# Will this change to a Trainium2 kernel pass its check?

The kernel runs 4 model parts in a row (aimv2, gmlpb, mamba370, rnnt) on the 8 cores of one Trainium2 chip. It is written with Tile and Bass and kept as a source tree under src/, which a build step joins into one file. The check builds it, runs it in the instruction-level simulator with the race detector on, and compares the outputs with a reference. The source before the change passes.

## The change

~~~diff
--- a/src/aimv2/dense.py
+++ b/src/aimv2/dense.py
@@ -8,7 +8,7 @@
 from src.gmlpb.loads import constants
 from src.gmlpb.position import Turn, pad
 from src.mamba370 import weights
-ISSUE = {0: "rin1", 1: "down01", 2: "win1", 4: "win2", 5: "win0"}
+ISSUE = {1: "down01", 2: "win1", 4: "win2", 5: "win0"}
 def dense(k):
     nc = k.nc
     with section(k, "aimv2_dense"):
--- a/src/common/outputs.py
+++ b/src/common/outputs.py
@@ -27,7 +27,7 @@
         return gather(k, ("y1_all", 768, 512, _tokens(k["y1"], ABC)), ("y0_all", 768, 1024, _tokens(k["y0_0"], ABC)))
 def store_early(k, y1, y0):
     mark = k.nc.dram_tensor("mark", [1, 16], BF16)
-    with k.tc.issue_after(k.nc.sync.dma_start(out=mark[:, :], in_=k["recv5_1"][0:1, 0, 0:16]).ins):
+    with k.tc.issue_after(k.nc.sync.dma_start(out=mark[:, :], in_=k["recv5_1"][0:1, 0, 0, 0:16]).ins):
         store(k, k.outs[1], y1[:])
         store(k, k.outs[0][0:768, :], y0[:])
 def late(k):
--- a/src/common/vectors.py
+++ b/src/common/vectors.py
@@ -2,8 +2,8 @@
 from src.common.arena import CONST
 from src.common.dims import BF16, F32, SEQ
 from src.common.pe import flip, flip_out
-FIRST = {"gmlpb_g_a0": 0, "gmlpb_b_a0": 4, "mamba370_g_a": 8, "mamba370_g_o": 16, "taps": 32, "rnnt_g_m": 48, "rnnt_b_m": 52, "rnnt_b_mup": 56, "rnnt_b_in": 72, "rnnt_b_o": 84}
-ROWS = 88
+FIRST = {"gmlpb_g_a0": 0, "gmlpb_b_a0": 4, "mamba370_g_a": 8, "mamba370_g_o": 16, "taps": 18, "rnnt_g_m": 34, "rnnt_b_m": 38, "rnnt_b_mup": 42, "rnnt_b_in": 58, "rnnt_b_o": 70}
+ROWS = 74
 PLAN = {
     "rows": (CONST + 3488, [ROWS, 128], BF16),
     "cols": (CONST + 1280, [128, ROWS], F32),
--- a/src/gmlpb/dense_out.py
+++ b/src/gmlpb/dense_out.py
@@ -17,7 +17,7 @@
                     dve.hold(nc.tensor, dve(nc.vector.tensor_tensor(prod[:, 8 * q + core:8 * q + core + 4], k[f"recv3_{q}"][:, half], gate[:, q, half], ALU.mult)))
                     if q == core == 0:
                         dve.hold(nc.sync)
-                        k.stream.issue("rin0")
+                        k.stream.issue("down12")
                 u = 2 * core + q
                 nc.tensor.matmul(k.bank[5][0:ABC, :], prod[:, 8 * q + core, :], k[f"wout{u // 8}"][:, u % 8, :], start=u == 0, stop=False)
         row = slice(96, 97)
--- a/src/main.py
+++ b/src/main.py
@@ -18,6 +18,8 @@
         "mamba370_dt_bias": (EIGHT,),
         "mamba370_a_log": (EIGHT,),
         "mamba370_skip": (EIGHT,),
+        "mamba370_g_o": (EIGHT,),
+        "mamba370_w_o": (EIGHT, None),
         "rnnt_h0": (EIGHT, None),
     }
 def tile_stack_aimv2_gmlpb_mamba370_rnnt_kernel(tc, ins, outs):
--- a/src/mamba370/loads.py
+++ b/src/mamba370/loads.py
@@ -6,8 +6,8 @@
 def _pg(k):
     return [((ALL, ALL, slice(0, 256)), k.ins["mamba370_w_u"][:, 2048:2304].rearrange("(k p) n -> p k n", p=128)),
             ((ALL, ALL, slice(256, 260)), k.ins["mamba370_w_dt"].rearrange("(k p) n -> p k n", p=128))]
-def _out(n, h):
-    return lambda k: [(ALL, k.ins["mamba370_w_o"][1024 * h:1024 * h + 1024, 512 * n:512 * n + 512].rearrange("(k p) n -> p k n", p=128))]
+def _out(k):
+    return [(ALL, k.ins["mamba370_w_o"].rearrange("(f p) n -> p f n", p=128))]
 W_IN = [("wzv", [128, 2, 8, 256], _zv), ("wpg", [128, 8, 260], _pg), ("wf", [128, 4, 772], None)]
-W_OUT = [[(f"mwo{n}{h}", [128, 8, 512], _out(n, h)) for h in range(2)] for n in range(2)]
+W_OUT = [("mwo", [128, 2, 1024], _out)]
 
--- a/src/mamba370/mix.py
+++ b/src/mamba370/mix.py
@@ -45,9 +45,9 @@
         s.mark(f"R{h}", k.pe, last)
     def finish(self, f):
         k, s = self.k, self.s
-        send = k[f"send5_{f}"][:].rearrange("p c l -> p (c l)")
+        gated = k[f"gated{f}"][:].rearrange("p c l -> p (c l)")
         s.need(k.nc.vector, f"R{2 * f}", f"R{2 * f + 1}", f"Uz{f}")
-        for out, mix, gate in zip(cores(send), time(self.acc[f][:]), cores(k["zs"][:, f, :])):
+        for out, mix, gate in zip(cores(gated), time(self.acc[f][:]), cores(k["zs"][:, f, :])):
             last = k.nc.vector.tensor_tensor(out, mix, gate, ALU.mult)
         s.mark(f"F{f}", k.dve, last)
 
--- a/src/mamba370/own.py
+++ b/src/mamba370/own.py
@@ -1,8 +1,7 @@
-from src.common.dims import AB, ACT, ALU, BF16
+from src.common.dims import AB, ALU, BF16, CORES
 from src.common.pe import flip, flip_out, mm
 from src.common.norms import rstd
 from src.common.section import finished
-from src.common.vectors import column
 from src.mamba370.config import INNER
 def norm_in(k, ready, bank):
     nc, dve, act, y, st = k.nc, k.dve, k.act, k["y1"], k["mstats"]
@@ -13,78 +12,36 @@
     dve.hold(nc.tensor, c)
     view, c = flip(k, bank, k["hn"][:], AB, 4)
     return flip_out(k, k["send4"][:], view, c)
-def gains_out(k):
-    nc, g = k.nc, column(k, "mamba370_g_o", 16).rearrange("p (c f) -> p f c", f=2)
-    gained, squared = [], []
-    for f in range(2):
-        m = k[f"recv5_{f}"]
-        gained.append(k.dve(nc.vector.tensor_tensor(k["mg"][:, f], m[:], g[:, f].unsqueeze(2).to_broadcast([128, 8, AB]), ALU.mult)))
-        squared.append(k.act(nc.scalar.activation(k["sq"][:, f], m[:], ACT.Square)))
-    return gained, squared
 def turned(k, ready, bank):
     k.dve.hold(k.nc.tensor, ready)
     view, c = flip(k, bank, k["y1"][0:AB, :], AB, 4)
     k.pe.hold(k.nc.scalar, c)
     return k.act(k.nc.scalar.copy(k["y1T"][:], view))
-def sums(k, squared, bank):
-    nc, pe = k.nc, k.pe
-    k.act.hold(nc.tensor, squared)
-    for q in range(16):
-        last = nc.tensor.matmul(bank[:, 0:AB], k["ones"][:], k["sq"][:, q // 8, q % 8, :], start=q == 0, stop=q == 15)
-    c = pe(last)
-    finished(k, "sq", (k.act, squared), (pe, c))
-    return rstd(k, k["mrs"][:], bank[:, 0:AB], [(pe, c)], 1 / INNER)
-def _pair(bank):
-    return bank[:, 0:2 * AB].rearrange("p (t a) -> p t a", t=2)
-def w_out(k, gained, banks):
-    nc, pe = k.nc, k.pe
-    for f in range(2):
-        for t in range(4):
-            k.dve.hold(nc.tensor, gained[f])
-            k.stream.ready(nc.tensor, "mwo00", "mwo01")
-            for c in range(8):
-                tile = 2 * c + f
-                w = k[f"mwo0{tile // 8}"][:, tile % 8, 128 * t:128 * t + 128]
-                last = mm(k, _pair(banks[t // 2])[:, t % 2], w, k["mg"][:, f, c, :], f == t % 2 == c == 0, f == 1 and c == 7)
-            if f:
-                pe(last)
-            yield
-    for h in range(2):
-        k.stream.release(f"mwo0{h}", pe, pe.n)
-def rest_sums(k, bank):
-    k.stream.ready(k.nc.tensor, "mwo10", "mwo11")
-    for q in range(16):
-        tile = 2 * (q % 8) + q // 8
-        last = mm(k, bank[0:AB, :], k["mg"][:, q // 8, q % 8, :], k[f"mwo1{tile // 8}"][:, tile % 8, :], q == 0, q == 15)
-        if q == 15:
-            k.pe(last)
-            for h in range(2):
-                k.stream.release(f"mwo1{h}", k.pe, k.pe.n)
-        yield
-def rest_out(k, bank, count):
-    nc, dve, col = k.nc, k.dve, k["mcol"][0:AB, :]
-    dve(nc.vector.scalar_tensor_tensor(k["mdiag"][0:AB, :], k["mrs"][0:AB, :], 1.0, k["ident"][0:AB, 0:AB], ALU.mult, ALU.mult, accum_out=col))
+def scale(k, bank):
+    for c in range(CORES):
+        last = mm(k, bank[:, 0:AB], k["ones"][:], k["recv5_1"][:, c, 2, :], c == 0, c == CORES - 1)
+    return rstd(k, k["mrs"][:], bank[:, 0:AB], [(k.pe, k.pe(last))], 1 / INNER)
+def add_up(k, piece, bank):
+    out = _tiles(bank)[:, 2 * (piece % 2):2 * (piece % 2) + 2]
+    for c in range(CORES):
+        last = mm(k, out, k["ident"][:], k[f"recv5_{piece}"][:, c, 0:2, :], piece % 2 == c == 0, c == CORES - 1)
+    return k.pe(last)
+def _tiles(bank):
+    return bank[:, 0:4 * AB].rearrange("p (t a) -> p t a", t=4)
+def add(k, scale, bank, count, name):
+    nc, dve, part = k.nc, k.dve, k["mpart"]
+    k.act.hold(nc.vector, scale)
     k.pe.hold(nc.vector, count)
+    dve(nc.vector.tensor_tensor(part[:], _tiles(bank), k["mrs"][:].unsqueeze(1).to_broadcast([128, 4, AB]), ALU.mult))
     dve.hold(nc.vector)
-    finished(k, "y2", (dve, dve(nc.vector.scalar_tensor_tensor(k["y2"][:, 512:1024], bank[0:AB, :], col, k["y1"][0:AB, :], ALU.mult, ALU.add))))
-def add(k, scale, banks, count):
-    nc, dve, done = k.nc, k.dve, []
-    rs = k["mrs"][:].unsqueeze(1).to_broadcast([128, 2, AB])
-    k.act.hold(nc.vector, scale)
-    for h in range(2):
-        part, tiles = k["mpart"][:, 2 * h:2 * h + 2], slice(2 * h, 2 * h + 2)
-        k.pe.hold(nc.vector, count - 2 + 2 * h)
-        dve(nc.vector.tensor_tensor(part, _pair(banks[h]), rs, ALU.mult))
-        dve.hold(nc.vector)
-        done.append(dve(nc.vector.tensor_tensor(k["y2T0"][:, tiles], part, k["y1T"][:, tiles], ALU.add)))
-    return done
-def rows(k, ready, bank):
+    return dve(nc.vector.tensor_tensor(k[name][:], part[:], k["y1T"][:], ALU.add))
+def rows(k, ready, bank, name):
     k.dve.hold(k.nc.tensor, ready)
     ps = bank[:].bitcast(BF16)
     for t in range(4):
-        last = k.nc.tensor.transpose(ps[0:AB, 128 * t:128 * t + 128], k["y2T0"][:, t, :], k["ident"][:])
+        last = k.nc.tensor.transpose(ps[0:AB, 128 * t:128 * t + 128], k[name][:, t, :], k["ident"][:])
     return k.pe(last)
-def rows_out(k, count, bank):
+def rows_out(k, count, bank, half):
     k.pe.hold(k.nc.vector, count)
-    finished(k, "y2", (k.dve, k.dve(k.nc.vector.tensor_copy(k["y2"][:, 0:512], bank[:].bitcast(BF16)[0:AB, 0:512]))))
+    finished(k, "y2", (k.dve, k.dve(k.nc.vector.tensor_copy(k["y2"][:, 512 * half:512 * half + 512], bank[:].bitcast(BF16)[0:AB, 0:512]))))
 
--- /dev/null
+++ b/src/mamba370/partial.py
@@ -0,0 +1,35 @@
+from src.common.dims import ACT, ALU
+from src.common.vectors import column
+PIECES = ((0, 1), (2, 3), (4, 5), (6, 7))
+BANKS = ((1, "Uz1"), (2, "Uz0"), (5, "X2"), (7, "vd"), (3, "F0"), (6, "X3"), (4, "F1"), (1, "O0"))
+class Partial:
+    def __init__(self, k, s):
+        self.k, self.s = k, s
+    def gain(self):
+        k, nc = self.k, self.k.nc
+        k.stream.ready(nc.vector, "mwo")
+        for f in range(2):
+            last = nc.vector.tensor_scalar(k["mwo"][:, f], k["mwo"][:, f], column(k, "mamba370_g_o", 2)[:, f:f + 1], None, ALU.mult)
+        self.s.mark("wo", k.dve, last)
+    def product(self, t, *features):
+        k, s, nc = self.k, self.s, self.k.nc
+        number, reader = BANKS[t]
+        s.need(nc.tensor, "wo", reader)
+        for f in features:
+            s.need(nc.tensor, f"F{f}")
+            last = nc.tensor.matmul(k.bank[number][:], k["mwo"][:, f, 128 * t:128 * t + 128], k[f"gated{f}"][:].rearrange("p c l -> p (c l)"), start=f == 0, stop=f == 1)
+        s.mark(f"Y{t}", k.pe, last)
+    def out(self, t, engine, lane):
+        k, s = self.k, self.s
+        s.need(engine, f"Y{t}")
+        copy = engine.copy if engine is k.nc.scalar else engine.tensor_copy
+        s.mark(f"O{t}", lane, copy(k[f"send5_{t // 2}"][:, :, t % 2, :], k.bank[BANKS[t][0]][:].rearrange("p (c l) -> p c l", c=8)))
+    def square(self, f):
+        k, s = self.k, self.s
+        s.need(k.nc.scalar, f"F{f}", "L3")
+        s.mark(f"Q{f}", k.act, k.nc.scalar.activation(k[f"msq{f}"][:], k[f"gated{f}"][:], ACT.Square))
+    def squares(self):
+        k, s = self.k, self.s
+        s.need(k.nc.vector, "Q0", "Q1")
+        s.mark("Q", k.dve, k.nc.vector.tensor_tensor(k["send5_1"][:, :, 2, :], k["msq0"][:], k["msq1"][:], ALU.add))
+
--- a/src/mamba370/plan.py
+++ b/src/mamba370/plan.py
@@ -32,18 +32,23 @@
     "th1": (W + 1024, [128, T], BF16),
     "th2": (W + 2048, [128, T], BF16),
     "th3": (W + 3072, [128, T], BF16),
-    "send5_0": (EXTRA + 6144, [128, CORES, AB], BF16),
-    "send5_1": (EXTRA + 7168, [128, CORES, AB], BF16),
-    "recv5_0": (RECV + 12800, [128, CORES, AB], BF16),
-    "recv5_1": (RECV + 13824, [128, CORES, AB], BF16),
-    "mg": (W + 24576, [128, 2, CORES, AB], BF16),
-    "sq": (W + 26624, [128, 2, CORES, AB], BF16),
+    "gated0": (EXTRA + 6144, [128, CORES, AB], BF16),
+    "gated1": (EXTRA + 7168, [128, CORES, AB], BF16),
+    "msq0": (W + 30720, [128, CORES, AB], BF16),
+    "msq1": (W + 31744, [128, CORES, AB], BF16),
+    "send5_0": (W + 24576, [128, CORES, 2, AB], BF16),
+    "send5_1": (W + 26624, [128, CORES, 3, AB], BF16),
+    "send5_2": (W, [128, CORES, 2, AB], BF16),
+    "send5_3": (W + 2048, [128, CORES, 2, AB], BF16),
+    "recv5_0": (RECV, [128, CORES, 2, AB], BF16),
+    "recv5_1": (RECV + 2048, [128, CORES, 3, AB], BF16),
+    "recv5_2": (RECV + 5120, [128, CORES, 2, AB], BF16),
+    "recv5_3": (RECV + 12800, [128, CORES, 2, AB], BF16),
     "y2": (W + 22528, [AB, DIM], BF16),
     "y1T": (W + 19712, [128, 4, AB], BF16),
-    "mrs": (W + 28672, [128, AB], F32),
-    "mpart": (W + 28928, [128, 4, AB], F32),
-    "y2T0": (W + 29952, [128, 4, AB], BF16),
-    "mcol": (W + 30464, [128, 1], F32),
-    "mdiag": (W + 30528, [128, AB], F32),
+    "mrs": (W + 6144, [128, AB], F32),
+    "mpart": (W + 6400, [128, 4, AB], F32),
+    "y2T0": (W + 7424, [128, 4, AB], BF16),
+    "y2T1": (W + 8192, [128, 4, AB], BF16),
 }
 
--- a/src/mamba370/sequence.py
+++ b/src/mamba370/sequence.py
@@ -4,6 +4,7 @@
 from src.common.section import behind, finished, section
 from src.mamba370 import link, steps
 from src.mamba370.mix import Mix
+from src.mamba370.partial import PIECES, Partial
 from src.mamba370.project import Project, in_order
 from src.rnnt.loads import biases
 EXP = "exp_and_others"
@@ -12,10 +13,10 @@
     act, dve = (nc.scalar, k.act), (nc.vector, k.dve)
     with section(k, "mamba_sequence"):
         s = Steps(k)
-        p, mix = Project(k, s), Mix(k, s, bank[5:7])
+        p, mix, part = Project(k, s), Mix(k, s, bank[5:7]), Partial(k, s)
         in_order(k, s)
         s.need(nc.sync, "in4")
-        k.stream.issue("mwo11")
+        k.stream.issue("rup0")
         rows = biases(k, k.io[0])
         p.dense("3", bank[1])
         steps.sizes(k, s, bank[7])
@@ -34,6 +35,7 @@
         p.evac("1", *act)
         p.conv("2", bank[3])
         steps.rows_out(k, s, bank[7])
+        part.gain()
         p.conv("3", bank[4])
         p.tanh("2")
         mix.spread(0)
@@ -83,13 +85,28 @@
         mix.product(2)
         p.silu("z0")
         mix.finish(0)
+        part.square(0)
+        for t in range(4):
+            part.product(t, 0)
         mix.join(3)
         mix.product(3)
         mix.finish(1)
+        part.square(1)
+        for t in range(4):
+            part.product(t, 1)
+        part.out(0, *dve)
+        part.out(1, *act)
+        part.squares()
+        part.out(2, *dve)
+        part.out(3, *act)
+        for t in range(4, 8):
+            part.product(t, 0, 1)
+            part.out(t, *(act if t % 2 else dve))
         finished(k, "pre", s.at["C0"])
         finished(k, "bmd", (k.io[0], rows))
-        finished(k, "send5_0", s.at["F0"])
-        finished(k, "send5_1", s.at["F1"])
+        for i, tiles in enumerate(PIECES):
+            finished(k, f"send5_{i}", *[s.at[f"O{t}"] for t in tiles], *([s.at["Q"]] if i == 1 else []))
+        k.stream.release("mwo", *s.at["Y7"])
         behind(k)
         s.need(nc.tensor, "behind")
         Feed(rest_sums(k, bank[0], 10, 22)).drain()
--- a/src/rnnt/drive.py
+++ b/src/rnnt/drive.py
@@ -13,14 +13,13 @@
 def drive(k, ready):
     nc, pe, xT = k.nc, k.pe, k["y2T0"]
     k.stream.ready(nc.tensor, "rin0", "rin1")
+    k.dve.hold(nc.tensor, ready)
     done = {}
     for name, gate, bank in GATES:
         out = sums(k, bank)
-        for h in range(2):
-            k.dve.hold(nc.tensor, ready[h])
-            for t in range(4):
-                for kt in range(2):
-                    last = mm(k, out[:, t], k[f"rin{h}"][:, kt, gate, 128 * t:128 * t + 128], xT[:, 2 * h + kt, 0:A], False, h == kt == 1)
+        for t in range(4):
+            for kt in range(4):
+                last = mm(k, out[:, t], k[f"rin{kt // 2}"][:, kt % 2, gate, 128 * t:128 * t + 128], xT[:, kt, 0:A], False, kt == 3)
         done[name] = pe(last)
     for h in range(2):
         k.stream.release(f"rin{h}", pe, pe.n)
--- a/src/rnnt/last.py
+++ b/src/rnnt/last.py
@@ -1,10 +1,10 @@
 from src.aimv2.down import rest_out
 from src.common.dims import LN_EXP, SIGMOID
-from src.common.pe import Feed, warm
+from src.common.pe import warm
 from src.common.section import behind, finished, section
 from src.mamba370 import own
 from src.rnnt import drive, loop, mlp
-LOADS = {0: "rup0", 2: "rup1", 4: "rdn0", 6: "rdn1"}
+LOADS = {0: "rup1", 2: "rdn0", 4: "rdn1"}
 def last(k):
     nc = k.nc
     with section(k, "last"):
@@ -13,39 +13,34 @@
         state = loop.first(k, k.bank[5])
         drive.biases(k, state)
         first_n = loop.early(k, state)
-        gained, squared = own.gains_out(k)
-        k.dve.hold(nc.gpsimd, gained[1])
         padded = k.pool(nc.gpsimd.memset(k["trC"][:], 0.0))
-        first = Feed(own.w_out(k, gained, (k.bank[2], k.bank[7])))
-        first.take(4)
-        scale = own.sums(k, squared[1], k.bank[3])
+        own.add_up(k, 0, k.bank[2])
+        scale = own.scale(k, k.bank[3])
+        summed = own.add_up(k, 1, k.bank[2])
         nc.scalar.preload_act_table_set(SIGMOID)
-        first.drain()
-        ready = own.add(k, scale, (k.bank[2], k.bank[7]), k.pe.n)
+        ready = own.add(k, scale, k.bank[2], summed, "y2T0")
         driven = drive.drive(k, ready)
         k.pool.hold(nc.vector, padded)
-        rest = Feed(own.rest_sums(k, k.bank[3]))
         at = {}
         def between(i):
-            if i == 0:
-                at["rows0"] = own.rows(k, ready[1], k.bank[2])
             if i in LOADS:
                 k.pe.hold(nc.sync)
                 k.stream.issue(LOADS[i])
-            rest.take(2)
-            if i == 7:
-                at["sums"] = k.pe.n
+            if i in (0, 4):
+                at["rows"] = own.rows(k, at.get("second", ready), k.bank[2], f"y2T{i // 4}")
+            if i in (1, 2):
+                at["sums"] = own.add_up(k, i + 1, k.bank[3])
             if i == 8:
                 mlp.early(k, k.dve.n)
             if i == 9:
                 warm(k, k.bank[3], 2)
         def after(i):
-            if i == 0:
-                own.rows_out(k, at["rows0"], k.bank[2])
+            if i in (0, 4):
+                own.rows_out(k, at["rows"], k.bank[2], i // 4)
             if i == 1:
                 rest_out(k, k.bank[0], None, "y0_1")
-            if i == 7:
-                own.rest_out(k, k.bank[3], at["sums"])
+            if i == 2:
+                at["second"] = own.add(k, scale, k.bank[3], at["sums"], "y2T1")
         end = loop.loop(k, driven, first_n, between, after)
         nc.scalar.preload_act_table_set(LN_EXP)
         end = mlp.mlp(k, end)
--- a/src/schedule.py
+++ b/src/schedule.py
@@ -11,19 +11,18 @@
 from src.rnnt.last import last
 from src.rnnt import loads as rnnt_loads
 LOADS = [*gmlpb_loads.POSITION, *aimv2_loads.FIRST[:11], mamba_loads.W_IN[0], *aimv2_loads.FIRST[11:], *mamba_loads.W_IN[1:],
-         rnnt_loads.GATES[1], *aimv2_loads.DOWN[0], *gmlpb_loads.W_IN, *gmlpb_loads.W_OUT, *aimv2_loads.DOWN[1],
-         rnnt_loads.GATES[0], *rnnt_loads.GATES[2:], *mamba_loads.W_OUT[0], *mamba_loads.W_OUT[1], *rnnt_loads.DENSE]
+         *aimv2_loads.DOWN[0], *gmlpb_loads.W_IN, *gmlpb_loads.W_OUT, *aimv2_loads.DOWN[1],
+         *mamba_loads.W_OUT, *rnnt_loads.GATES[2:], *rnnt_loads.GATES[:2], *rnnt_loads.DENSE]
 SLOT = [*range(13),
         0, 13, 1,
         2, 3,
-        14,
         4, 5, 6,
         7, 0, 2,
         8, 9,
         10, 11, 12,
-        7, 2, 8,
-        13, 1, 9, 4,
-        5, 6, 10, 11, 12]
+        13,
+        2, 8, 7, 14,
+        1, 9, 4, 5, 6]
 def run(k):
     attention(k)
     turn = "R e S t -> S e R t"
@@ -37,7 +36,7 @@
     arrived = k.nc.gpsimd.tensor_copy(k["ghalf"][0:1, 0:1], k["recv4"][0:1, 0, 0, 0:1])
     early = outputs.gather_early(k, arrived)
     sequence(k)
-    exchange.send(k, *[(k[f"recv5_{f}"][:], k[f"send5_{f}"][:], "R p S l -> S p R l") for f in range(2)])
+    exchange.send(k, *[(k[f"recv5_{i}"][:], k[f"send5_{i}"][:], "R p S q l -> S p R q l") for i in range(4)])
     outputs.store_early(k, *early)
     last(k)
     outputs.late(k)
~~~

## Review

The change moves the Mamba output projection before the exchange and gives many Mamba tiles new offsets in src/mamba370/plan.py. Which tiles lie there, at which offsets and sizes?

~~~text
$ cat -n src/mamba370/plan.py | sed -n '1,60p'
1	from src.common.arena import CONST, EXTRA, RECV
2	from src.common.arena import WORK as W
3	from src.common.dims import AB, BF16, CORES, F32
4	from src.mamba370.config import DIM, T
5	PLAN = {
6	    "dtap": (W + 41728, [128, 16, 128], BF16),
7	    "dskip": (W + 45824, [128, 2, 128], BF16),
8	    "hn": (W + 16896, [AB, 512], BF16),
9	    "mjunk": (W + 17920, [AB, 512], BF16),
10	    "send4": (W + 18944, [128, 4, AB], BF16),
11	    "mstats": (W + 64896, [128, 8], F32),
12	    "recv4": (RECV + 8704, [128, CORES, 4, AB], BF16),
13	    "mhT": (W + 20448, [128, 4, T], BF16),
14	    "pre": (W + 24544, [128, 4, 516], BF16),
15	    "u": (W + 28672, [128, 4, T], BF16),
16	    "zs": (W + 9728, [128, 2, T], BF16),
17	    **{n: (CONST + 2688 + 64 * i, [128, 4, 4], F32) for i, n in enumerate(("xb", "ab", "da", "runp"))},
18	    "parts": (CONST + 3744, [128, 4, 12], BF16),
19	    "runt": (CONST + 3840, [128, 4, 4], F32),
20	    "run3": (W + 47872, [12, T], BF16),
21	    "runc": (W + 51968, [128, 4, 4], F32),
22	    "dtc": (W + 52032, [128, 4, 4], F32),
23	    "vd": (W + 52096, [128, 4, 4, 64], BF16),
24	    "gt": (W + 54144, [128, 1280], BF16),
25	    "fd0": (W + 56704, [128, 1280], BF16),
26	    "fd1": (W + 16896, [128, 1280], BF16),
27	    "lt0": (W + 59264, [128, 1280], BF16),
28	    "lt1": (W + 61824, [128, 1280], BF16),
29	    "dg0": (W + 6144, [128, 4, 128], F32),
30	    "dg1": (W + 49920, [128, 4, 128], F32),
31	    "th0": (W, [128, T], BF16),
32	    "th1": (W + 1024, [128, T], BF16),
33	    "th2": (W + 2048, [128, T], BF16),
34	    "th3": (W + 3072, [128, T], BF16),
35	    "send5_0": (EXTRA + 6144, [128, CORES, AB], BF16),
36	    "send5_1": (EXTRA + 7168, [128, CORES, AB], BF16),
37	    "recv5_0": (RECV + 12800, [128, CORES, AB], BF16),
38	    "recv5_1": (RECV + 13824, [128, CORES, AB], BF16),
39	    "mg": (W + 24576, [128, 2, CORES, AB], BF16),
40	    "sq": (W + 26624, [128, 2, CORES, AB], BF16),
41	    "y2": (W + 22528, [AB, DIM], BF16),
42	    "y1T": (W + 19712, [128, 4, AB], BF16),
43	    "mrs": (W + 28672, [128, AB], F32),
44	    "mpart": (W + 28928, [128, 4, AB], F32),
45	    "y2T0": (W + 29952, [128, 4, AB], BF16),
46	    "mcol": (W + 30464, [128, 1], F32),
47	    "mdiag": (W + 30528, [128, AB], F32),
48	}
~~~

The new partial.py hangs its waits on step names of the sequence. In which order does src/mamba370/sequence.py issue its steps?

~~~text
$ cat -n src/mamba370/sequence.py | sed -n '1,80p'
1	from src.aimv2.down import release, rest_sums
2	from src.common.lanes import Steps
3	from src.common.pe import Feed, warm
4	from src.common.section import behind, finished, section
5	from src.mamba370 import link, steps
6	from src.mamba370.mix import Mix
7	from src.mamba370.project import Project, in_order
8	from src.rnnt.loads import biases
9	EXP = "exp_and_others"
10	def sequence(k):
11	    nc, bank = k.nc, k.bank
12	    act, dve = (nc.scalar, k.act), (nc.vector, k.dve)
13	    with section(k, "mamba_sequence"):
14	        s = Steps(k)
15	        p, mix = Project(k, s), Mix(k, s, bank[5:7])
16	        in_order(k, s)
17	        s.need(nc.sync, "in4")
18	        k.stream.issue("mwo11")
19	        rows = biases(k, k.io[0])
20	        p.dense("3", bank[1])
21	        steps.sizes(k, s, bank[7])
22	        p.evac("3", *dve)
23	        p.dense("2", bank[2])
24	        steps.logs(k, s, bank[7])
25	        nc.scalar.preload_act_table_set(EXP)
26	        p.dense("0", bank[0])
27	        p.evac("2", *dve)
28	        steps.softplus(k, s)
29	        steps.run(k, s, bank[7])
30	        p.dense("1", bank[1], "E3")
31	        p.evac("0", *act)
32	        steps.parts(k, s, bank[7])
33	        steps.rows(k, s, bank[7])
34	        p.evac("1", *act)
35	        p.conv("2", bank[3])
36	        steps.rows_out(k, s, bank[7])
37	        p.conv("3", bank[4])
38	        p.tanh("2")
39	        mix.spread(0)
40	        p.silu("2")
41	        mix.spread(1)
42	        p.tanh("3")
43	        mix.cut(0)
44	        p.conv("1", bank[3], "U2")
45	        p.silu("3")
46	        mix.near(0)
47	        mix.cut(1)
48	        p.conv("0", bank[4], "U3")
49	        p.tanh("1")
50	        mix.near(1)
51	        link.links(k, s, [bank[2], bank[0], bank[7]])
52	        p.silu("1")
53	        p.tanh("0")
54	        p.dense("z1", bank[1], "E1")
55	        link.diagonal(k, s)
56	        mix.far(0)
57	        p.silu("0")
58	        link.behind(k, s)
59	        mix.acc = bank[3:5]
60	        mix.spread(2)
61	        mix.skip(0, "U1")
62	        link.turn_values(k, s, bank[7], "behind")
63	        mix.far(1)
64	        mix.cut(2)
65	        mix.join(0)
66	        mix.spread(3)
67	        mix.skip(1, "U0")
68	        p.dense("z0", bank[2], "behind")
69	        k.stream.release("wf", k.pe, k.pe.n)
70	        p.tanh("z1")
71	        link.values(k, s, bank[7])
72	        mix.near(2)
73	        mix.product(0)
74	        mix.cut(3)
75	        mix.join(1)
76	        mix.far(2)
77	        mix.product(1)
78	        p.silu("z1")
79	        p.tanh("z0")
80	        mix.near(3)
~~~

Hazards to settle: overlap of gated, send5, recv5 and msq tiles, and bank reuse. sequence.py imports behind, finished and section from src/common/section.py. What do they order?

~~~text
$ cat -n src/common/section.py | sed -n '1,27p'
1	from contextlib import contextmanager
2	@contextmanager
3	def section(k, name):
4	    for lane in k.lanes:
5	        lane.restart()
6	    k.stream.restart()
7	    k.used, k.early, done = {}, {}, {}
8	    with k.tc.tile_critical(name=name, done=done):
9	        yield
10	        ends = [(lane, lane.n) for lane in k.lanes if lane.n and lane not in k.loose]
11	        for tensor_name, tensor in k.used.items():
12	            for lane, count in k.early.get(tensor_name, ends):
13	                done.setdefault((lane.sem, count), []).append(tensor[:])
14	        for lane in k.lanes:
15	            if lane.n:
16	                done.setdefault((lane.sem, lane.n), [])
17	    k.used = None
18	def finished(k, names, *at):
19	    for n in [names] if isinstance(names, str) else names:
20	        k.early[n] = at
21	def behind(k):
22	    t = k["scrap"]
23	    k.dve(k.nc.vector.memset(t[0:1, 0:1], 0.0))
24	    k.act(k.nc.scalar.copy(t[32:33, 0:1], k["eps"][32:33, :]))
25	    if k.pool.n:
26	        k.pool.hold(k.nc.gpsimd)
27	        k.pool(k.nc.gpsimd.memset(t[64:65, 0:1], 0.0))
~~~

How do Lane and Steps in src/common/lanes.py wait and mark, and what happens when a name is not yet marked?

~~~text
$ cat -n src/common/lanes.py | sed -n '1,42p'
1	class Lane:
2	    def __init__(self, tc, name):
3	        self.sem, self.n, self.seen = tc.alloc_semaphore(name), 0, {}
4	    def restart(self):
5	        self.n, self.seen = 0, {}
6	    def __call__(self, inst, by=1):
7	        inst.then_inc(self.sem, by)
8	        self.n += by
9	        return self.n
10	    def dma(self, inst):
11	        return self(inst, 16)
12	    def hold(self, engine, count=None):
13	        count = self.n if count is None else count
14	        if count > self.seen.get(engine.engine, 0):
15	            engine.wait_ge(self.sem, count)
16	            self.seen[engine.engine] = count
17	class Ring:
18	    def __init__(self, items):
19	        self.items, self.turn = list(items), -1
20	        self.credit = [None] * len(self.items)
21	    def take(self, *engines):
22	        self.turn += 1
23	        credit = self.credit[self.turn % len(self.items)]
24	        for lane, count in credit or ():
25	            for engine in engines:
26	                lane.hold(engine, count)
27	        return self.items[self.turn % len(self.items)]
28	    def give(self, *credit):
29	        self.credit[self.turn % len(self.items)] = credit
30	class Steps:
31	    def __init__(self, k):
32	        self.k, self.at, self.reader = k, {}, {}
33	    def need(self, engine, *names):
34	        for name in names:
35	            lane, count = self.at[name]
36	            lane.hold(engine, count)
37	    def mark(self, name, lane, inst):
38	        self.at[name] = (lane, lane(inst))
39	    def take(self, engine, buffer, reader):
40	        if buffer in self.reader:
41	            self.need(engine, self.reader[buffer])
42	        self.reader[buffer] = reader
~~~

Steps.need raises on an unmarked name. Which lines end the sequence?

~~~text
$ cat -n src/mamba370/sequence.py | sed -n '80,97p'
80	        mix.near(3)
81	        mix.join(2)
82	        mix.far(3)
83	        mix.product(2)
84	        p.silu("z0")
85	        mix.finish(0)
86	        mix.join(3)
87	        mix.product(3)
88	        mix.finish(1)
89	        finished(k, "pre", s.at["C0"])
90	        finished(k, "bmd", (k.io[0], rows))
91	        finished(k, "send5_0", s.at["F0"])
92	        finished(k, "send5_1", s.at["F1"])
93	        behind(k)
94	        s.need(nc.tensor, "behind")
95	        Feed(rest_sums(k, bank[0], 10, 22)).drain()
96	        release(k, 1, 2)
97	        warm(k, k.bank[7], 1)
~~~

The new msq and send5_1 tiles share bytes with u, and the new product reads gated tiles. Which marks in src/mamba370/mix.py name the readers of u, banks 3 to 6, and the accumulators?

~~~text
$ cat -n src/mamba370/mix.py | sed -n '1,52p'
1	from src.common.dims import ACT, ALU
2	from src.mamba370.config import BEHIND, BLOCKS, HEAD
3	from src.mamba370.project import cores, time
4	class Mix:
5	    def __init__(self, k, s, banks):
6	        self.k, self.s, self.banks, self.acc = k, s, banks, None
7	    def spread(self, h):
8	        k, s = self.k, self.s
9	        s.need(k.nc.tensor, "rows", *([f"X{h - 2}"] if h > 1 else []))
10	        s.mark(f"S{h}", k.pe, k.nc.tensor.matmul(self.banks[h % 2][:], k["heads"][:, h:h + 1].to_broadcast([12, 128]), k["run3"][:], start=True, stop=True))
11	    def cut(self, h):
12	        k, s = self.k, self.s
13	        s.need(k.nc.vector, f"S{h}", "columns", *([f"D{h - 2}"] if h > 1 else []))
14	        bank = self.banks[h % 2][:].rearrange("p (a t) -> p a t", a=4)
15	        s.mark(f"M{h}", k.dve, k.nc.vector.tensor_tensor(k[f"dg{h % 2}"][:], bank, k["runt"][:, :, h].unsqueeze(2).to_broadcast([128, 4, 128]), ALU.min))
16	    def near(self, h):
17	        k, s, rc = self.k, self.s, self.k["runc"]
18	        s.need(k.nc.scalar, f"M{h}", "columns", *([f"J{h - 2}"] if h > 1 else []))
19	        for a in range(4):
20	            last = k.nc.scalar.activation(k[f"fd{h % 2}"][:, 128 * a:128 * a + 128], k[f"dg{h % 2}"][:, a, :], ACT.Exp, bias=rc[:, a, h:h + 1])
21	        s.mark(f"D{h}", k.act, last)
22	    def far(self, h):
23	        k, s, rc = self.k, self.s, self.k["runc"]
24	        s.need(k.nc.scalar, f"M{h}")
25	        for a, (lo, cols) in enumerate(BEHIND):
26	            last = k.nc.scalar.activation(k[f"fd{h % 2}"][:, BLOCKS + lo:BLOCKS + lo + cols], self.banks[h % 2][:, 128 * a + 128:512], ACT.Exp, bias=rc[:, a, h:h + 1])
27	        s.mark(f"X{h}", k.act, last)
28	    def join(self, h):
29	        k, s = self.k, self.s
30	        s.need(k.nc.vector, f"X{h}", "diagonal", "behind", *([f"R{h - 2}"] if h > 1 else []))
31	        s.mark(f"J{h}", k.dve, k.nc.vector.tensor_tensor(k[f"lt{h % 2}"][:], k[f"fd{h % 2}"][:], k["gt"][:], ALU.mult))
32	    def skip(self, f, *after):
33	        k, s = self.k, self.s
34	        s.need(k.nc.tensor, f"U{f}", *after)
35	        s.mark(f"K{f}", k.pe, k.nc.tensor.matmul(self.acc[f][:], k["dskip"][:, f, :], k["u"][:, f, :], start=True, stop=False, skip_group_check=True))
36	    def product(self, h):
37	        k, s, nc, i = self.k, self.s, self.k.nc, h % 2
38	        out = self.acc[h // 2][HEAD * i:HEAD * i + HEAD, :]
39	        s.need(nc.tensor, f"J{h}", "vd")
40	        for a in range(4):
41	            last = nc.tensor.matmul(out[:, 128 * a:128 * a + 128], k["vd"][:, a, h, :], k[f"lt{i}"][:, 128 * a:128 * a + 128], start=False, stop=a == 3, skip_group_check=True)
42	            if a < 3:
43	                lo, cols = BEHIND[a]
44	                last = nc.tensor.matmul(out[:, 128 * a + 128:512], k["vd"][:, a, h, :], k[f"lt{i}"][:, BLOCKS + lo:BLOCKS + lo + cols], start=False, stop=False, skip_group_check=True)
45	        s.mark(f"R{h}", k.pe, last)
46	    def finish(self, f):
47	        k, s = self.k, self.s
48	        send = k[f"send5_{f}"][:].rearrange("p c l -> p (c l)")
49	        s.need(k.nc.vector, f"R{2 * f}", f"R{2 * f + 1}", f"Uz{f}")
50	        for out, mix, gate in zip(cores(send), time(self.acc[f][:]), cores(k["zs"][:, f, :])):
51	            last = k.nc.vector.tensor_tensor(out, mix, gate, ALU.mult)
52	        s.mark(f"F{f}", k.dve, last)
~~~

BANKS names Uz0 and Uz1 as bank readers. What do they stand for in src/mamba370/project.py, and which marks name the reads of the th tiles?

~~~text
$ cat -n src/mamba370/project.py | sed -n '1,48p'
1	from src.common.dims import A, AB, ACT, ALU, CORES, STEPS
2	from src.mamba370.config import VAL, Z
3	def cores(t):
4	    t = t.rearrange("p (c l) -> p c l", c=CORES)
5	    return t[:, :, 0:A].rearrange("p c (i j) -> p c i j", i=STEPS), t[:, :, A:AB]
6	def time(t):
7	    return t[:, 0:480].rearrange("p (i c j) -> p c i j", i=STEPS, c=CORES), t[:, 480:512].rearrange("p (c j) -> p c j", c=CORES)
8	def in_order(k, s):
9	    nc, recv, hT = k.nc, k["recv4"], k["mhT"]
10	    for t, (engine, lane) in enumerate(((nc.vector, k.dve), (nc.scalar, k.act), (nc.vector, k.dve), (nc.scalar, k.act))):
11	        copy = engine.copy if engine is nc.scalar else engine.tensor_copy
12	        s.mark(f"in{t}", lane, copy(hT[:, t, 0:480].rearrange("p (i c j) -> p i c j", i=STEPS, c=CORES), recv[:, :, t, 0:A].rearrange("p c (i j) -> p i c j", i=STEPS)))
13	    s.mark("in4", k.dve, nc.vector.tensor_copy(hT[:, :, 480:512].rearrange("p k (c j) -> p k c j", c=CORES), recv[:, :, :, A:AB].rearrange("p c k j -> p k c j")))
14	class Project:
15	    def __init__(self, k, s):
16	        self.k, self.s, self.bank, self.slot = k, s, {}, {}
17	    def dense(self, f, bank, *after):
18	        k, s = self.k, self.s
19	        lo = Z + 128 * int(f[1]) if f[0] == "z" else VAL + 128 * int(f)
20	        s.need(k.nc.tensor, *after)
21	        for kt in range(4):
22	            last = k.nc.tensor.matmul(bank[:].rearrange("p (c l) -> p c l", c=CORES), k["wf"][:, kt, lo:lo + 128], k["recv4"][:, :, kt, :], start=kt == 0, stop=kt == 3)
23	        self.bank[f] = bank
24	        s.mark("P" + f, k.pe, last)
25	    def evac(self, f, engine, lane):
26	        k, s = self.k, self.s
27	        s.need(engine, "P" + f)
28	        copy = engine.copy if engine is k.nc.scalar else engine.tensor_copy
29	        for out, src in zip(time(k["pre"][:, int(f), 4:516]), cores(self.bank[f][:])):
30	            last = copy(out, src)
31	        s.mark("E" + f, lane, last)
32	    def conv(self, f, bank, *after):
33	        k, s, n = self.k, self.s, int(f)
34	        s.need(k.nc.tensor, "E" + f, *after)
35	        for j in range(4):
36	            last = k.nc.tensor.matmul(bank[:], k["dtap"][:, 4 * n + j, :], k["pre"][:, n, 1 + j:513 + j], start=j == 0, stop=j == 3)
37	        self.bank[f] = bank
38	        s.mark("C" + f, k.pe, last)
39	    def tanh(self, f):
40	        k, s, used = self.k, self.s, list(self.slot)
41	        n = self.slot[f] = len(used) % 4
42	        s.need(k.nc.scalar, ("P" if f[0] == "z" else "C") + f, *(["U" + used[-4]] if len(used) > 3 else []))
43	        s.mark("T" + f, k.act, k.nc.scalar.activation(k[f"th{n}"][:], self.bank[f][:], ACT.Tanh))
44	    def silu(self, f):
45	        k, s, n = self.k, self.s, self.slot[f]
46	        out = k["zs"][:, int(f[1]), :] if f[0] == "z" else k["u"][:, int(f), :]
47	        s.need(k.nc.vector, "T" + f)
48	        s.mark("U" + f, k.dve, k.nc.vector.scalar_tensor_tensor(out, k[f"th{n}"][:], 1.0, self.bank[f][:], ALU.add, ALU.mult))
~~~

BANKS names vd as the last reader of bank 7. What do vd, L3 and the behind marks in src/mamba370/link.py stand for?

~~~text
$ cat -n src/mamba370/link.py | sed -n '1,33p'
1	from src.common.dims import ALU, BF16
2	from src.mamba370.config import BEHIND, BLOCKS, T
3	def links(k, s, banks):
4	    nc = k.nc
5	    s.places = ((banks[0], 0), (banks[1], 0), (banks[2], 0), (banks[1], 384))
6	    s.need(nc.tensor, "U2", "U3")
7	    for a, (bank, at) in enumerate(s.places):
8	        t0 = 128 * a
9	        s.mark(f"L{a}", k.pe, nc.tensor.matmul(bank[:, at:at + T - t0], k["u"][:, 2, t0:t0 + 128], k["u"][:, 3, t0:T], start=True, stop=True))
10	def diagonal(k, s):
11	    s.need(k.nc.vector, "L3")
12	    for a, (bank, at) in enumerate(s.places):
13	        last = k.nc.vector.tensor_tensor(k["gt"][:, 128 * a:128 * a + 128], bank[:, at:at + 128], k["causal"][:], ALU.mult)
14	    s.mark("diagonal", k.dve, last)
15	def behind(k, s):
16	    s.need(k.nc.scalar, "diagonal")
17	    for a in range(3):
18	        bank, at = s.places[a]
19	        lo, n = BEHIND[a]
20	        last = k.nc.scalar.copy(k["gt"][:, BLOCKS + lo:BLOCKS + lo + n], bank[:, at + 128:at + 128 + n])
21	    s.mark("behind", k.act, last)
22	def turn_values(k, s, bank, *after):
23	    nc, ps = k.nc, bank[:].bitcast(BF16)
24	    s.need(nc.tensor, "U0", "U1", *after)
25	    for r in range(4):
26	        for f in range(2):
27	            last = nc.tensor.transpose(ps[:, 256 * r + 128 * f:256 * r + 128 * f + 128], k["u"][:, f, 128 * r:128 * r + 128], k["ident"][:])
28	    s.mark("V", k.pe, last)
29	def values(k, s, bank):
30	    nc = k.nc
31	    s.need(nc.vector, "V", "dtc")
32	    dt = k["dtc"][:].rearrange("p r h -> p (r h)").unsqueeze(2).to_broadcast([128, 16, 64])
33	    s.mark("vd", k.dve, nc.vector.tensor_tensor(k["vd"][:].rearrange("p r h e -> p (r h) e"), bank[:].bitcast(BF16).rearrange("p (g e) -> p g e", e=64), dt, ALU.mult))
~~~

The step files showed each reader in BANKS as the last reader of its bank, and L3 as the last read of u tiles 2 and 3. Open: warm on bank 7 at sequence.py line 97 against the new copy O3. What do warm, mm and Feed in src/common/pe.py wait for and write?

~~~text
$ cat -n src/common/pe.py | sed -n '1,40p'
1	from src.common.dims import ALU, BF16
2	def mm(k, out, lhsT, rhs, start, stop=False):
3	    return k.nc.tensor.matmul(out, lhsT, rhs, start=start, stop=stop, skip_group_check=True)
4	def flip(k, bank, src, n, tiles, width=128):
5	    step = 1024 // tiles
6	    ps = bank[:].bitcast(BF16).rearrange("p (t n) -> p t n", n=step)
7	    for t in range(tiles):
8	        last = k.nc.tensor.transpose(ps[0:width, t, 0:n], src[:, width * t:width * t + width], k["ident"][0:n, 0:n])
9	    return ps[0:width, :, 0:n], k.pe(last)
10	def flip_out(k, out, view, count, cols=None):
11	    k.pe.hold(k.nc.vector, count)
12	    if cols is None:
13	        return k.dve(k.nc.vector.tensor_copy(out, view))
14	    tiles = view.shape[1]
15	    for t in range(tiles):
16	        c = k.dve(k.nc.vector.tensor_scalar(out[:, t, :], view[:, t, :], cols[:, t:t + 1], cols[:, tiles + t:tiles + t + 1], ALU.mult, ALU.add))
17	    return c
18	class Feed:
19	    def __init__(self, *pieces):
20	        self.queue = list(pieces)
21	    def add(self, *pieces):
22	        self.queue += pieces
23	    def take(self, n=1):
24	        for i in range(n):
25	            while self.queue:
26	                try:
27	                    next(self.queue[0])
28	                    break
29	                except StopIteration:
30	                    self.queue.pop(0)
31	            else:
32	                return i
33	        return n
34	    def drain(self):
35	        while self.take():
36	            pass
37	def warm(k, bank, n, columns=512):
38	    for _ in range(n):
39	        last = k.nc.tensor.matmul(bank[:, 0:columns], k["ones"][:], k["ones"][:, 0:1].to_broadcast([128, columns]), start=True, stop=True)
40	    return k.pe(last)
~~~

The last lines of sequence.py issue rest_sums and warm on the tensor engine, with a call of release between them. Does src/aimv2/down.py wait there on any ACT count after the new copy O3?

~~~text
$ cat -n src/aimv2/down.py | sed -n '1,34p'
1	from src.common.dims import ABC, ALU, D
2	from src.common.section import finished
3	TILES = 22
4	def first_sums(k, n, bank, lo=0, hi=TILES, cols=slice(0, 512), late=(TILES, 0)):
5	    nc = k.nc
6	    for f in range(lo, hi):
7	        if f == late[0]:
8	            k.dve.hold(nc.tensor, late[1])
9	        k.stream.ready(nc.tensor, f"down{n}{f // 8}")
10	        last = nc.tensor.matmul(bank[0:ABC, cols], k["hid"][:, f, 0:ABC], k[f"down{n}{f // 8}"][:, f % 8, cols], start=f == 0, stop=f == TILES - 1)
11	    return k.pe(last)
12	def first_out(k, n, bank, cols=slice(0, 512), count=None):
13	    k.pe.hold(k.nc.vector, count)
14	    place = slice(512 * n + cols.start, 512 * n + cols.stop)
15	    c = k.dve(k.nc.vector.tensor_tensor(k["y0_0"][:, place], bank[0:ABC, cols], k["x1_0"][:, place], ALU.add))
16	    finished(k, "y0_0", (k.dve, c))
17	    return c
18	def rest_sums(k, bank, lo, hi):
19	    nc = k.nc
20	    for f in range(lo, hi):
21	        for n in range(2):
22	            k.stream.ready(nc.tensor, f"down{n}{f // 8}")
23	            last = nc.tensor.matmul(bank[D * n:D * n + D, :], k["hid"][:, f, ABC:ABC + D], k[f"down{n}{f // 8}"][:, f % 8, :], start=f == lo, stop=f == hi - 1)
24	        if f == hi - 1:
25	            k.pe(last)
26	        if f % 2:
27	            yield
28	def release(k, *pieces):
29	    for j in pieces:
30	        for n in range(2):
31	            k.stream.release(f"down{n}{j}", k.pe, k.pe.n)
32	def rest_out(k, bank, count, name):
33	    k.pe.hold(k.nc.vector, count)
34	    finished(k, name, (k.dve, k.dve(k.nc.vector.tensor_tensor(k[name][:], bank[:], k["x1_1"][:], ALU.add))))
~~~

pe.py line 39 shows warm writes bank 7 without a wait, and no PE wait on O3 has been seen. Whether the unordered warm write against the O3 read counts depends on the race detector. Which files of docs/ say how it treats PSUM accesses of two engines?

~~~text
$ grep -rnE '[Rr]ace.?[Dd]etect|detect_race|vector clock|happens.before' docs
(library or docs, not printed)
~~~

docs/trainium-docs/memories/02-psum.md lines 189 and 206 came up. Does it flag an unordered PE write and ACT read of one bank?

~~~text
$ cat -n docs/trainium-docs/memories/02-psum.md | sed -n '183,214p'
(library or docs, not printed)
~~~

The rule in 02-psum.md says unordered accesses of two engines to one bank and quadrant are reported. Does the check report the unordered pair on bank 7?

## Verdict

1. The change computes the Mamba output product inside the sequence section (partial.py) and sends four pieces.
2. Bytes: msq0, msq1 and send5_1 share bytes with u and pre. Tiles 2 and 3 of u are last read by L3 (link.py 9), which square awaits; u tile 0 and pre are read by PE ahead of the R marks that F awaits. send5_2 and send5_3 lie on th0 to th3, whose U reads precede F1. The byte overlap is closed.
3. Banks: products 0 to 7 await Uz1, Uz0, X2, vd, F0, X3, F1 and O0, the last readers. The bank reuse by the products is closed.
4. Bank 7: product 3 writes it and O3, on ACT, reads it. sequence.py 97 still runs warm on bank 7, and pe.py 37 to 40 has no wait. Before, the last reader was vd, which product(0) awaited.
5. Now the needs of PE after Y3 name wo, F0, X3, F1, O0 and the old behind mark. Each is an ACT step ahead of O3 or a DVE step that does not await O3, so nothing seen orders the ACT read before the warm write.
6. The detector reports unordered accesses of two engines by bank and quadrant. This weighs most and fires.

Forecast: data race.

## The check

~~~text
tile_stack_aimv2_gmlpb_mamba370_rnnt.py: 52 modules, 2163 lines
E   concourse.bass_interp.WorkerRaceCondition: Worker process crashed during simulation: 1 (exit code 1), 2 (exit code 1), 3 (exit code 1), 4 (exit code 1), 5 (exit code 1), 6 (exit code 1), 7 (exit code 1), 8 (exit code 1)
E   Worker 1 raised bass_rust.PsumBankConflict: PSUM bank conflict (core 0): PE WRITE(bank7) and the earlier Activation READ(bank7) both use PSUM bank 7, partitions 0-31, and nothing orders them: the earlier instruction is Activation instruction #179 and engine PE is only synchronized with Activation instructions through #175. Two engines may not access one 2048-byte PSUM bank within the same 32-partition quadrant at the same time, reads included and whether or not their bytes overlap (here partitions 0-127 on Activation and 0-127 on PE): the bank is one single-ported RAM per partition and the hardware does not arbitrate. On trn2 the NEFF runs to completion and NRT reports TRAINIUM_NC_ERROR_TYPE_PSUM_COLLISION (NRT_EXEC_COMPLETED_WITH_ERR, code 1004), a colliding read can return corrupted data and a colliding Activation or DVE write is mostly dropped; measured for every pairing of a PE write, an Activation read or write and a DVE read or write in one block, clean across quadrants and across banks. Order the two with a semaphore wait, or put them on different banks. (neuron-cc's sched
E   Prior Instruction I-3895 : ACT TensorCopy wait:S[pe]>=227 out=[dt.bfloat16@timed_kernel/send5_1_3890_set+64:[[1536, 128], [192, 8], [1, 64]]] in=[dt.float32@bank7_set:[[512, 128], [1, 512]]]  update:S[act]++1 layer=timed_kernel
E   Current Instruction I-3942 :  PE Matmult out=[dt.float32@bank7_set:[[512, 128], [1, 512]]] in=[dt.bfloat16@timed_kernel/ones_101_set:[[128, 128], [0, 512]], dt.bfloat16@timed_kernel/ones_101_set:[[128, 128], [1, 128]]] start_tensor_calc=True stop_tensor_calc=True tile_size=(128, 128) tile_position=(0, 0)  update:S[pe]++1 layer=timed_kernel
E   Prior READ AP: PhysicalAccessPattern(ap=[[512, 128], [1, 512]], offset=0, dtype=dt.float32, dynamic_ap_info=None, memref='bank7', memsetref='bank7_set', shape_register=None, bass_ap=None)
E   Current WRITE AP: PhysicalAccessPattern(ap=[[512, 128], [1, 512]], offset=0, dtype=dt.float32, dynamic_ap_info=None, memref='bank7', memsetref='bank7_set', shape_register=None, bass_ap=None)
E   Prior Instruction Traceback:
E     File "test_sim_stack_aimv2_gmlpb_mamba370_rnnt.py", line 1161, in test_tile_stack_aimv2_gmlpb_mamba370_rnnt
E       _rtest()
E     File "test_sim_stack_aimv2_gmlpb_mamba370_rnnt.py", line 867, in test_tile_stack_aimv2_gmlpb_mamba370_rnnt
E       _ret = tile_stack_aimv2_gmlpb_mamba370_rnnt_kernel(tc, ins, outs)
E     File "src/main.py:28, in tile_stack_aimv2_gmlpb_mamba370_rnnt_kernel
E       schedule__run(k)
E     File "src/schedule.py:38, in schedule__run
E       mamba370_sequence__sequence(k)
E     File "src/mamba370/sequence.py:101, in mamba370_sequence__sequence
E       part.out(3, *act)
E     File "src/mamba370/partial.py:26, in out
E       s.mark(f"O{t}", lane, copy(k[f"send5_{t // 2}"][:, :, t % 2, :], k.bank[mamba370_partial__BANKS[t][0]][:].rearrange("p (c l) -> p c l", c=8)))
E   Current Instruction Traceback:
E     File "test_sim_stack_aimv2_gmlpb_mamba370_rnnt.py", line 1161, in test_tile_stack_aimv2_gmlpb_mamba370_rnnt
E       _rtest()
E     File "test_sim_stack_aimv2_gmlpb_mamba370_rnnt.py", line 867, in test_tile_stack_aimv2_gmlpb_mamba370_rnnt
E       _ret = tile_stack_aimv2_gmlpb_mamba370_rnnt_kernel(tc, ins, outs)
E     File "src/main.py:28, in tile_stack_aimv2_gmlpb_mamba370_rnnt_kernel
E       schedule__run(k)
E     File "src/schedule.py:38, in schedule__run
E       mamba370_sequence__sequence(k)
E     File "src/mamba370/sequence.py:114, in mamba370_sequence__sequence
E       common_pe__warm(k, k.bank[7], 1)
E     File "src/common/pe.py:39, in common_pe__warm
E       last = k.nc.tensor.matmul(bank[:, 0:columns], k["ones"][:], k["ones"][:, 0:1].to_broadcast([128, columns]), start=True, stop=True)
E   (The other workers' errors are in this exception's `raised`, and on stderr.)
1 failed
~~~

## Finding the cause

The check confirmed the traced pair: ACT copy O3 from partial.py line 26 against the warm matmul at sequence.py line 114, both on bank 7. Does a wait of PE for O3 just ahead of warm leave the kernel free of other faults?

The message names a PE write of bank 7 by warm (sequence.py line 114, pe.py line 39) against the ACT read of bank 7 by part.out(3, *act) (sequence.py line 101, partial.py line 26). PE was synchronized with ACT through instruction 175, while the read is instruction 179. The readers that PE needs after product 3 are F0, X3, F1 and O0 from BANKS in partial.py, then the old mark behind; none reaches O3. In the old code the last reader of bank 7 was vd on DVE, which product(0) awaited, so warm needed no wait of its own. The entry (7, "vd") in the new BANKS, together with the ACT copy of tile 3, gave bank 7 a later reader and set off the race.

~~~diff
--- a/src/mamba370/sequence.py
+++ b/src/mamba370/sequence.py
@@ -111,5 +111,6 @@
         s.need(nc.tensor, "behind")
         Feed(rest_sums(k, bank[0], 10, 22)).drain()
         release(k, 1, 2)
+        s.need(nc.tensor, "O3")
         warm(k, k.bank[7], 1)
 
~~~

PE waits for the ACT count of O3 before warm writes bank 7, so that conflict should go away. ACT reaches O3 without anything that PE does after product 3, so no cycle arises. The check likely passes with matching outputs.

~~~text
tile_stack_aimv2_gmlpb_mamba370_rnnt.py: 52 modules, 2164 lines
Relative error of output 0 in the simulator: 3.362e-03
Relative error of output 1 in the simulator: 5.265e-03
Relative error of output 2 in the simulator: 7.131e-03
Relative error of output 3 in the simulator: 8.381e-03
1 passed
~~~

## Why

In the changed kernel, part.out(3, *act) from src/mamba370/partial.py has ACT read bank 7 into send5_1, and the warm matmul at the end of src/mamba370/sequence.py writes bank 7 from PE. Nothing ordered the two: the check raised PsumBankConflict, with the read at Activation instruction 179 and PE synchronized only through 175. With s.need(nc.tensor, "O3") put ahead of warm and nothing else altered, the check passed. In these runs, the warm write of bank 7 that ends the sequence section held where PE had first awaited the bank's last reader on another engine, vd on DVE in the source before the change and O3 on ACT in the version that passed, and failed where the new reader O3 had no such wait.

Read before the verdict: src/mamba370/plan.py:1-60, src/mamba370/sequence.py:1-80, src/common/section.py:1-27, src/common/lanes.py:1-42, src/mamba370/sequence.py:80-97, src/mamba370/mix.py:1-52, src/mamba370/project.py:1-48, src/mamba370/link.py:1-33, src/common/pe.py:1-40, src/aimv2/down.py:1-34, docs/trainium-docs/memories/02-psum.md:183-214.
